# Will this change to a Trainium2 kernel pass its check?

The kernel runs 3 model parts in a row (starcoder3, gmlpb, pe) on the 8 cores of one Trainium2 chip. It is written with Tile and Bass and kept as a source tree under src/, which a build step joins into one file. The check builds it, runs it in the instruction-level simulator with the race detector on, and compares the outputs with a reference. The source before the change passes.

## The change

~~~diff
--- a/src/common/arena.py
+++ b/src/common/arena.py
@@ -8,8 +8,8 @@
     "mixed": 4,
     "beside": (5, 6, 7),
     "first_norm": (0, 1, 2, 3, 4),
-    "queries": (0, 1, 2, 3, 4, 5),
-    "rotation": (6, 7),
+    "queries": (2, 3, 4, 5, 6, 7),
+    "rotation": (0, 1),
     "turn_a": (1, 2, 3),
     "hidden": (0, 1, 2, 3, 4, 5),
     "sums_b": (6, 7),
--- a/src/common/attention.py
+++ b/src/common/attention.py
@@ -1,9 +1,9 @@
 from src.common.flip import flip
 from src.common.softmax import exponent, scale_rows
 class Tile:
-    def __init__(self, query, keys, masks, value, n, out, bank, last):
+    def __init__(self, query, keys, masks, value, n, out, bank, last, written=lambda: None):
         self.query, self.keys, self.masks, self.value, self.n = query, keys, masks, value, n
-        self.out, self.bank, self.last = out, bank, last
+        self.out, self.bank, self.last, self.written = out, bank, last, written
 class Attention:
     def __init__(self, k, scores, weights, turned, banks, small):
         self.k, self.scores, self.weights, self.turned, self.banks, self.small = k, scores, weights, turned, banks, small
@@ -13,6 +13,7 @@
         k, width, keys = self.k, 128 * tile.n, tile.keys()
         scores = k.bank(self.scores.take(k.PE))[:, 0:width]
         view = scores if len(keys.shape) == 2 else scores.rearrange("q (t c p) -> q t c p", c=8, p=16)
+        k.PE.wait(tile.written())
         last = k.pe.matmul(view, tile.query(), keys, start=True, stop=not tile.masks)
         for i, (at, mask) in enumerate(tile.masks):
             cols = scores[:, 128 * at : 128 * at + 128]
--- a/src/common/rope.py
+++ b/src/common/rope.py
@@ -7,7 +7,7 @@
         raw = k.mem[self.raws.take(k.ACT)][:, 0 : psum.shape[-1]]
         k.ACT.wait(ready)
         return raw, k.ACT.mark(k.act.activation(raw, psum, ACT.Identity, bias=bias, scale=scale))
-    def finish(self, out, raw, ready, cos, sin, view=lambda ap: ap):
+    def finish(self, out, raw, ready, cos, sin, view=lambda ap: ap, at=None):
         k, n = self.k, cos.shape[-1]
         bank = k.bank(self.banks.take(k.PE))[:, 0:n]
         k.PE.wait(ready)
@@ -21,6 +21,7 @@
         k.DVE.wait_own()
         self.banks.free(free)
         done = k.DVE.mark(k.dve.tensor_tensor(out, t1, t2, OP.add))
-        self.raws.free([turned, free], self.raws.at)
+        if at is not None:
+            self.raws.free([turned, free], at)
         return done
 
--- a/src/gmlpb/layer.py
+++ b/src/gmlpb/layer.py
@@ -20,13 +20,11 @@
 def block(k, b, x, meet, late):
     m = k.mem
     rows.stats(k, b, x)
-    k.rest.fill("gm_norm")
+    k.rest.fill(f"gm_norm{b}")
     rows.turn(k, b, x)
     meet.gather(m[f"gm_h{b}"][:], m["gm_h_own"][:], "R q b t -> S q b R t")
     rows.add_bias(k, b, x)
     k.rest.fill("gm_h")
-    if b == 0:
-        positions.constants(k, 1)
     features.gates(k, b)
     stats, all_ = m["gm_stats"][:].rearrange("p t s -> p (t s)"), m[f"gm_allstats{b}"][:]
     meet.gather(all_.rearrange("p c t s -> p c (t s)"), stats, "R p f -> S p R f")
@@ -34,7 +32,9 @@
     features.values(k, b)
     if b:
         enter.tables(k)
-    k.rest.fill("gm_stats")
+    else:
+        positions.constants(k, 1)
+    k.rest.fill(f"gm_stats{b}")
     features.normalize(k, b)
     features.mix(k, b)
     features.output(k, b)
--- a/src/pe/qkv.py
+++ b/src/pe/qkv.py
@@ -29,8 +29,7 @@
                 copied = k.ACT.mark(k.act.activation(value[:], psum, ACT.Identity, bias=k.vec("pe_b_v"), scale=1.0))
                 k.over(copied, 2)
         for name, raw, at, point in begun:
-            raws.at = at
-            rotation.finish(m[f"pe_{name}"][:], raw, point, cos, sin)
+            rotation.finish(m[f"pe_{name}"][:], raw, point, cos, sin, at=at)
         k.PE.wait(copied)
         view, turned = flip(k, 5, [value[:, P * i : P * i + P] for i in range(TILES)], m["ident"][:], P)
         k.ACT.wait(turned)
--- a/src/schedule.py
+++ b/src/schedule.py
@@ -15,7 +15,7 @@
     k.stream, k.side_stream = Stream(k, "sp", k.sp, 12), Stream(k, "act", k.act, 5)
     with k.tc.manual_schedule():
         program(k)
-GAPS = {"upA": 0, "low": 3, "gm_norm": 1, "gm_h": 3, "gm_stats": 2, "gm_parts": 2}
+GAPS = {"upA": 0, "low": 3, "gm_norm0": 2, "gm_norm1": 1, "gm_h": 3, "gm_stats0": 1, "gm_stats1": 2, "gm_parts": 2}
 GAPS |= {"pe_norm": 1, "pe_h": 5, "pe_qkv": 2, "pe_parts": 1, "pe_h2": 4}
 def program(k):
     k.rest = Rest(k, GAPS)
--- a/src/starcoder3/attend.py
+++ b/src/starcoder3/attend.py
@@ -4,10 +4,10 @@
 from src.common.parts import Parts
 from src.common.weave import run as run_woven
 from src.common.weave import weave
-from src.starcoder3.config import COLS, HEADS, P, TILES, WINDOW_TILES
+from src.starcoder3.config import A, B, COLS, HEADS, P, TILES, WINDOW_TILES
 OUT = BANKS["mixed"]
-def query_tile(k, t, head):
-    m, first = k.mem, max(0, t - WINDOW_TILES + 1)
+def query_tile(k, t, head, ready):
+    m, first, chunk = k.mem, max(0, t - WINDOW_TILES + 1), A if t < B.first else B
     n, bank = t - first + 1, OUT
     return Tile(
         query=lambda: m["sc_q"][:, head, P * t : P * t + P],
@@ -18,24 +18,26 @@
         out=lambda: k.bank(bank)[:, P * head : P * head + P],
         bank=bank,
         last=head == HEADS - 1,
+        written=lambda: [ready[head, chunk], ready["k", chunk]],
     )
 def project(k, parts, t, j, ready=None):
     m, cols = k.mem, slice(512 * j, 512 * j + 512)
     pairs = [(m["sc_mix"][:, h, P * t : P * t + P], m[f"sc_wo{h}"][:, cols]) for h in range(HEADS)]
     parts.group(f"sc_part{t}", m[f"sc_part{t}"][:, cols], pairs, ready)
 class Woven:
-    def __init__(self, k):
-        self.k, self.extra = k, []
+    def __init__(self, k, queries):
+        self.k, self.extra, self.queries = k, [], queries
         weights, turned = Ring([f"sc_p{i}" for i in range(3)]), Ring([f"sc_pT{i}" for i in range(3)])
         self.att = Attention(k, Ring(BANKS["scores"]), weights, turned, Ring(BANKS["turned"]), k.mem["small"])
+        queries.rotation.banks = self.att.banks
         self.banks = Ring(BANKS["beside"])
         self.parts = Parts(k, self.banks)
-        steps = [query_tile(k, t, head) for t in range(TILES) for head in range(HEADS)]
+        steps = [query_tile(k, t, head, queries.ready) for t in range(TILES) for head in range(HEADS)]
         self.it = weave(k, self.att, steps, HEADS, self.mixed_out, self.pieces)
     def pieces(self, i):
         late = i - HEADS - 2
         if late < 0:
-            return []
+            return self.queries.jobs(i, self.banks)
         t, first = late // HEADS, 2 * (late % HEADS)
         work = [lambda mixed, j=j: project(self.k, self.parts, t, j, mixed[t]) for j in (first, first + 1)]
         return work + [self.extra.pop(0) for _ in range(min(2, len(self.extra)))]
--- a/src/starcoder3/layer.py
+++ b/src/starcoder3/layer.py
@@ -14,7 +14,7 @@
 from src.starcoder3.config import A, B, COLS, LAST, TILES, UP_BLOCKS
 def first_loads(k):
     k.stream.send(loads.rows(k))
-    k.side_stream.send([loads.affine(k), loads.vectors(k), loads.rotation(k), loads.bias_kv(k)])
+    k.side_stream.send([loads.affine(k)])
     k.stream.send([load for g in range(4) for load in loads.w_kv(k, g)])
     k.stream.send([loads.w_q(k, g) for g in range(4)], max_dma_last_dim=768)
 def other_vectors(k):
@@ -28,6 +28,7 @@
         table(k, ACT.Exp)
         warm(k, 28, "start")
         ln1.affine(k)
+        k.side_stream.send([loads.bias_kv(k), loads.vectors(k), loads.rotation(k)])
         ln1.run(k)
         ln1.send(k, meet)
         kv.run(k)
@@ -40,10 +41,11 @@
     other_vectors(k)
     for c in (A, B):
         residual.add_bias(k, c, "b_o")
-    q.run(k)
+    k.queries = q.Queries(k)
+    k.queries.run()
     k.stream.send([loads.w_up(k, 3)])
 def attention(k):
-    m, woven = k.mem, attend.Woven(k)
+    m, woven = k.mem, attend.Woven(k, k.queries)
     outs = [m[f"sc_recv{t}"][:] for t in range(TILES)] + [m[f"sc_h2{c.name}{half}"][:] for c in (A, B) for half in range(2)]
     with meeting(k, outs) as meet:
         woven.run("sc_att0", 11)
--- a/src/starcoder3/ln1.py
+++ b/src/starcoder3/ln1.py
@@ -33,7 +33,7 @@
         k.ACT.mark(k.act.copy(out, view.rearrange("p j (i g) -> p i g j", g=PIECES)))
 def vectors(k):
     with section(k, "sc_vectors"):
-        turn_vectors(k, 0, 4, scaled=[("sc_b_q", SCALE)])
+        turn_vectors(k, 0, 5, scaled=[("sc_b_q", SCALE)])
 def send(k, meet):
     for g in range(len(GROUPS)):
         meet.gather_turned(k.mem[f"sc_h{g}"][:], k.mem[f"sc_h_own{g}"])
@@ -41,12 +41,12 @@
     m = k.mem
     with section(k, "sc_tables"):
         for i, name in enumerate(("sc_cos", "sc_sin")):
-            view = k.bank16(4 + i)[:, 0:TOKENS].rearrange("d (j p) -> d j p", p=P)
+            view = k.bank16(i)[:, 0:TOKENS].rearrange("d (j p) -> d j p", p=P)
             for half in range(2):
                 for j in range(TILES):
                     block = m["sc_rot_raw"][:, i, j, :]
                     turned = k.pe.transpose(view[64 * half : 64 * half + 64, j, :], block, m["ident"][:])
             k.ACT.wait(k.PE.mark(turned))
             out = m[name][:].rearrange("d (p j) -> d j p", p=P)
-            k.over(k.ACT.mark(k.act.copy(out, view)), name, 4 + i)
+            k.over(k.ACT.mark(k.act.copy(out, view)), name, i)
 
--- a/src/starcoder3/plan.py
+++ b/src/starcoder3/plan.py
@@ -23,7 +23,8 @@
     at("sc_n2A", [A.rows, WIDTH], BF16, RB, ("sc_collectA", "sc_collectA"))
     at("sc_n2B", [48, WIDTH], BF16, RB + SLOT, ("sc_collectA", "sc_upA"))
     for t in range(TILES):
-        at(f"sc_part{t}", [128, WIDTH], BF16, RB + SLOT * t, ("sc_att", "sc_att" if t < 2 else "sc_collectA"))
+        part = ("sc_collectA" if t == 4 else "sc_att", "sc_att" if t < 2 else "sc_collectA")
+        at(f"sc_part{t}", [128, WIDTH], BF16, RB + SLOT * t, part)
         at(f"sc_recv{t}", [128, WIDTH], BF16, RC + SLOT * t, ("sc_att", "sc_collectA"))
         at(f"sc_low_part{t}", [128, 512], BF16, RB + SLOT * t, ("sc_upB", "gm_0"))
         at(f"sc_low_recv{t}", [128, 512], BF16, RC + SLOT * t, ("sc_upA", "gm_0"))
@@ -59,7 +60,6 @@
     at("sc_v_dup", [ROWS, 8, 128], BF16, RC + 3 * SLOT, ("start", "sc_kv"))
     at("sc_rot_raw", [128, 2, TILES, 64], BF16, RC + 3 * SLOT + 2048, ("start", "sc_ln1"))
     at("vec_rows0", [128, 128], BF16, RC + 3 * SLOT + 4608, ("start", "sc_q"))
-    at("sc_k_raw", [128, 8, ROWS], BF16, RC + 4 * SLOT, ("start", "sc_q"))
 def attention(at, places):
     s = places["att"]
     at("sc_q", [128, HEADS, TOKENS], BF16, s, ("sc_q", "sc_att"))
@@ -68,10 +68,12 @@
     for i in range(3):
         at(f"sc_p{i}", [128, 512], BF16, s + 6400 + 1024 * i, ("sc_att", "sc_att"))
         at(f"sc_pT{i}", [128, 512], BF16, s + 9472 + 1024 * i, ("sc_att", "sc_att"))
-        at(f"sc_raw{i}", [128, 384], BF16, s + 6400 + 768 * i, ("sc_q", "sc_q"))
+    for i in range(3):
+        at(f"sc_raw{i}", [128, 384], BF16, RB + 4 * SLOT + 768 * i, ("sc_q", "sc_att"))
     for i in range(4):
-        at(f"sc_turn{i}", [128, 384], BF16, s + 8704 + 768 * i, ("sc_q", "sc_q"))
+        at(f"sc_turn{i}", [128, 384], BF16, RB + 4 * SLOT + 2304 + 768 * i, ("sc_q", "sc_att"))
+    at("sc_k_raw", [128, 8, ROWS], BF16, places["bias0"] + 1024, ("start", "sc_att"))
     at("sc_mix", [128, HEADS, TOKENS], BF16, places["mix"], ("sc_att", "sc_collectA"))
-    at("sc_cos", [128, TOKENS], BF16, places["h2own"], ("start", "sc_q"))
-    at("sc_sin", [128, TOKENS], BF16, places["h2own"] + 1280, ("start", "sc_q"))
+    at("sc_cos", [128, TOKENS], BF16, places["h2own"], ("start", "sc_att"))
+    at("sc_sin", [128, TOKENS], BF16, places["h2own"] + 1280, ("start", "sc_att"))
 
--- a/src/starcoder3/q.py
+++ b/src/starcoder3/q.py
@@ -2,41 +2,59 @@
 from src.common.order import Ring, section
 from src.common.rope import Rotation
 from src.common.rows import by_tile, natural
-from src.starcoder3.config import CHUNKS, GROUPS, HEADS, KT, LAST, P, SCALE
-def group(k, pair, g):
-    m, (head, c, bank) = k.mem, pair
-    out, first = by_tile(k.bank(bank)[:, 0 : c.size]), sum(GROUPS[:g])
+from src.starcoder3.config import A, B, CHUNKS, GROUPS, HEADS, KT, LAST, P, SCALE
+def bank_of(head, chunk):
+    return BANKS["queries"][head + HEADS * CHUNKS.index(chunk)]
+def group(k, head, c, g):
+    m = k.mem
+    out, first = by_tile(k.bank(bank_of(head, c))[:, 0 : c.size]), sum(GROUPS[:g])
     for i in range(GROUPS[g]):
         kt = first + i
         w = m[f"sc_wq{kt // 6}"][:, kt % 6, P * head : P * head + P]
         moving = natural(m[f"sc_h{g}"][:, :, i, :], c.first, c.n)
         product = k.pe.matmul(out, w, moving, start=kt == 0, stop=kt == KT - 1)
     return k.PE.mark(product)
-def run(k):
-    m = k.mem
-    with section(k, "sc_q"):
-        pairs = [(head, c, BANKS["queries"][2 * head + i]) for head in range(HEADS) for i, c in enumerate(CHUNKS)]
-        for g in range(LAST):
-            for pair in pairs:
-                group(k, pair, g)
-        raws, banks = Ring([f"sc_raw{i}" for i in range(3)]), Ring(BANKS["rotation"])
-        rotation = Rotation(k, "half_turn", raws, [f"sc_turn{i}" for i in range(4)], banks)
-        for c in CHUNKS:
-            raw, cols = natural(m["sc_k_raw"][:], c.first, c.n), c.cols
-            rotation.finish(m["sc_kT"][:, cols], raw, None, m["sc_cos"][:, cols], m["sc_sin"][:, cols], by_tile)
-        begun = None
-        for pair in pairs + [None]:
-            if pair:
-                head, c, bank = pair
-                ready, psum = group(k, pair, LAST), k.bank(bank)[:, 0 : c.size]
-            if begun:
-                (h, b), (raw, at, point) = begun
-                raws.at = at
-                out = m["sc_q"][:, h, b.cols]
-                rotation.finish(out, raw, point, m["sc_cos"][:, b.cols], m["sc_sin"][:, b.cols])
-            if pair:
-                raw, point = rotation.start(psum, ready, k.vec("sc_b_q", head), SCALE)
-                begun = (head, c), (raw, raws.at, point)
-                k.over(point, bank)
-        banks.over(k)
+class Queries:
+    def __init__(self, k):
+        self.k, self.raws, self.begun = k, Ring([f"sc_raw{i}" for i in range(3)]), []
+        self.rotation = Rotation(k, "half_turn", self.raws, [f"sc_turn{i}" for i in range(4)], Ring(BANKS["rotation"]))
+        self.ready = {}
+    def start(self, head, c):
+        k, ready = self.k, group(self.k, head, c, LAST)
+        psum = k.bank(bank_of(head, c))[:, 0 : c.size]
+        raw, point = self.rotation.start(psum, ready, k.vec("sc_b_q", head), SCALE)
+        self.begun.append((head, c, raw, self.raws.at, point))
+        return point
+    def finish(self):
+        m, (head, c, raw, at, point) = self.k.mem, self.begun.pop(0)
+        out, cos, sin = m["sc_q"][:, head, c.cols], m["sc_cos"][:, c.cols], m["sc_sin"][:, c.cols]
+        self.ready[head, c] = self.rotation.finish(out, raw, point, cos, sin, at=at)
+    def keys(self, c):
+        m = self.k.mem
+        raw, out, cos, sin = natural(m["sc_k_raw"][:], c.first, c.n), m["sc_kT"], m["sc_cos"], m["sc_sin"]
+        self.ready["k", c] = self.rotation.finish(out[:, c.cols], raw, None, cos[:, c.cols], sin[:, c.cols], by_tile)
+    def run(self):
+        k = self.k
+        with section(k, "sc_q"):
+            for g in range(LAST):
+                for c in CHUNKS:
+                    for head in range(HEADS):
+                        group(k, head, c, g)
+            for head in range(HEADS):
+                k.over(self.start(head, A), bank_of(head, A))
+                if head:
+                    self.finish()
+            self.keys(A)
+            self.finish()
+            self.rotation.banks.over(k)
+    def jobs(self, i, banks):
+        def start(mixed):
+            banks.free(self.start(i, B), at=i)
+        def finish(mixed):
+            self.finish()
+        def keys(mixed):
+            self.keys(B)
+        if i < HEADS:
+            return [start, finish] if i else [start]
+        return [finish, keys] if i == HEADS else []
 
~~~

## Review

The diff moves sc_k_raw to places["bias0"] + 1024 and sc_raw and sc_turn to RB + 4 * SLOT in src/starcoder3/plan.py, and lengthens sc_cos and sc_sin at places["h2own"] into sc_att. Which tiles occupy those bytes, from which section until which, and what are SLOT, RB and the places?

~~~text
$ cat -n src/starcoder3/plan.py | sed -n '1,80p'
1	from src.common.kern import BF16, F32
2	from src.starcoder3.config import A, B, CHUNKS, COLS, GROUPS, HALF, HEADS, KT, P, PIECE, PIECES, ROWS, TILES, TOKENS, UP_BLOCKS, WIDTH
3	SLOT = 6144
4	RA, RB, RC, RD, RE, RF, S = 0, 31232, 61952, 92672, 129536, 147968, 166400
5	def place(k, s):
6	    at = k.mem.place
7	    weights(at)
8	    first_norm(at)
9	    for i, c in enumerate(CHUNKS):
10	        at(f"sc_x1{c.name}", [c.rows, WIDTH], BF16, s + 6144 * i, ("start", "end"))
11	    s += 12288
12	    at("sc_bias_kv", [1, 512], BF16, s, ("start", "sc_kv"))
13	    places = {"bias0": s, "att": s + 4096, "mix": s + 16640, "h2own": s + 20480, "end": s + 24320}
14	    attention(at, places)
15	    for h in range(2):
16	        at(f"sc_h2A_own{h}", [128, HALF, A.rows], BF16, places["bias0"] + 2048 + 768 * h, ("sc_collectA", "sc_upA"))
17	        own = places["end"] + 3200 if h else places["h2own"] + 2560
18	        at(f"sc_h2B_own{h}", [128, HALF, B.rows], BF16, own, ("sc_collectA", "sc_upA"))
19	        at(f"sc_h2A{h}", [128, 8, HALF, A.rows], BF16, RA + 6400 * h, ("sc_collectA", "sc_upA"))
20	        at(f"sc_h2B{h}", [128, 8, HALF, B.rows], BF16, RA + 12800 + 9216 * h, ("sc_collectA", "sc_upB"))
21	    at("sc_hidA", [128, UP_BLOCKS, 256], BF16, places["att"], ("sc_upA", "gm_1"))
22	    at("sc_hidB", [128, UP_BLOCKS, 384], BF16, places["att"] + 3072, ("sc_upA", "pe_in"))
23	    at("sc_n2A", [A.rows, WIDTH], BF16, RB, ("sc_collectA", "sc_collectA"))
24	    at("sc_n2B", [48, WIDTH], BF16, RB + SLOT, ("sc_collectA", "sc_upA"))
25	    for t in range(TILES):
26	        at(f"sc_part{t}", [128, WIDTH], BF16, RB + SLOT * t, ("sc_att", "sc_att" if t < 2 else "sc_collectA"))
27	        at(f"sc_recv{t}", [128, WIDTH], BF16, RC + SLOT * t, ("sc_att", "sc_collectA"))
28	        at(f"sc_low_part{t}", [128, 512], BF16, RB + SLOT * t, ("sc_upB", "gm_0"))
29	        at(f"sc_low_recv{t}", [128, 512], BF16, RC + SLOT * t, ("sc_upA", "gm_0"))
30	        at(f"sc_high_part{t}", [128, 512 * (COLS - 1)], BF16, RB + SLOT * t + 1024, ("gm_0", "pe_in"))
31	        at(f"sc_high_recv{t}", [128, 512 * (COLS - 1)], BF16, RD + 5120 * t, ("gm_0", "end"))
32	    at("sc_affine", [128, 4, KT], F32, places["end"] + 2560, ("start", "sc_upA"))
33	    at("vec_rows1", [128, 128], BF16, places["end"] + 2944, ("start", "sc_upA"))
34	    at("sc_affine_raw", [4 * PIECES, P * PIECE], BF16, RC + 4 * SLOT + 1280, ("start", "sc_ln1"))
35	    at("sc_y0", [ROWS, 512], BF16, places["end"], ("gm_0", "end"))
36	    return places
37	def weights(at):
38	    for g in range(4):
39	        at(f"sc_wk{g}", [128, 6, 256], BF16, RB + SLOT * g, ("start", "sc_kv"))
40	        at(f"sc_wv{g}", [128, 6, 256], BF16, RB + SLOT * g + 3072, ("start", "sc_kv"))
41	        at(f"sc_wq{g}", [128, 6, 384], BF16, RE + 4608 * g, ("start", "sc_q"))
42	        at(f"sc_wup{g}", [128, 6, 768], BF16, RD + 9216 * g, ("sc_att" if g == 3 else "start", "sc_upB"))
43	    for h in range(HEADS):
44	        at(f"sc_wo{h}", [128, WIDTH], BF16, RF + SLOT * h, ("start", "sc_collectA"))
45	    for b in range(UP_BLOCKS):
46	        base, first = (RE, "sc_att") if b < 3 else (RF, "sc_upA")
47	        at(f"sc_wdown{b}", [128, WIDTH], BF16, base + SLOT * (b % 3), (first, "gm_1"))
48	def first_norm(at):
49	    at("sc_x_0", [ROWS, WIDTH // 2], BF16, RC, ("start", "sc_ln1"))
50	    at("sc_x_1", [ROWS, WIDTH // 2], BF16, RB + 4 * SLOT, ("start", "sc_ln1"))
51	    at("sc_n", [ROWS, WIDTH], BF16, RC + SLOT, ("start", "sc_ln1"))
52	    own, slots = RC + 2 * SLOT, (RA, RA + 6400, RA + 12800, RA + 22016, RD + 27648)
53	    for g, n in enumerate(GROUPS):
54	        at(f"sc_h_own{g}", [128, n, ROWS], BF16, own, ("start", "sc_kv"))
55	        at(f"sc_h{g}", [128, 8, n, ROWS], BF16, slots[g], ("start", "sc_q"))
56	        own += 160 * n
57	    at("sc_k_rows", [ROWS, 256], BF16, RC + 2 * SLOT + 3840, ("start", "sc_kv"))
58	    at("sc_k_dup", [128, 8, ROWS], BF16, RC + 2 * SLOT + 4352, ("start", "sc_kv"))
59	    at("sc_v_dup", [ROWS, 8, 128], BF16, RC + 3 * SLOT, ("start", "sc_kv"))
60	    at("sc_rot_raw", [128, 2, TILES, 64], BF16, RC + 3 * SLOT + 2048, ("start", "sc_ln1"))
61	    at("vec_rows0", [128, 128], BF16, RC + 3 * SLOT + 4608, ("start", "sc_q"))
62	    at("sc_k_raw", [128, 8, ROWS], BF16, RC + 4 * SLOT, ("start", "sc_q"))
63	def attention(at, places):
64	    s = places["att"]
65	    at("sc_q", [128, HEADS, TOKENS], BF16, s, ("sc_q", "sc_att"))
66	    at("sc_kT", [128, TOKENS], BF16, s + 3840, ("sc_q", "sc_att"))
67	    at("sc_v", [128, TILES, 128], BF16, s + 5120, ("sc_kv", "sc_att"))
68	    for i in range(3):
69	        at(f"sc_p{i}", [128, 512], BF16, s + 6400 + 1024 * i, ("sc_att", "sc_att"))
70	        at(f"sc_pT{i}", [128, 512], BF16, s + 9472 + 1024 * i, ("sc_att", "sc_att"))
71	        at(f"sc_raw{i}", [128, 384], BF16, s + 6400 + 768 * i, ("sc_q", "sc_q"))
72	    for i in range(4):
73	        at(f"sc_turn{i}", [128, 384], BF16, s + 8704 + 768 * i, ("sc_q", "sc_q"))
74	    at("sc_mix", [128, HEADS, TOKENS], BF16, places["mix"], ("sc_att", "sc_collectA"))
75	    at("sc_cos", [128, TOKENS], BF16, places["h2own"], ("start", "sc_q"))
76	    at("sc_sin", [128, TOKENS], BF16, places["h2own"] + 1280, ("start", "sc_q"))
~~~

Those lines place sc_h4 at RD + 27648, where sc_wup3 (RD + 9216 * 3) begins in sc_att, and sc_wdown0 to sc_wdown2 over the sc_wq tiles from sc_att on. Hazards: chunk B's last group now reads sc_h4 and sc_wq3 while attention runs; sc_raw and sc_turn share bytes with sc_part4; sc_k_raw moves to bias0 + 1024; banks change hands. Where does src/starcoder3/layer.py, a file of the diff, issue the sc_wup3 and sc_wdown loads, vectors and sections?

~~~text
$ cat -n src/starcoder3/layer.py | sed -n '1,80p'
1	from src.common.arena import BANKS
2	from src.common.exchange import meeting
3	from src.common.order import Ring, section
4	from src.common.parts import Parts
5	from src.common.kern import ACT
6	from src.common.setup import table, warm
7	from src.gmlpb import layer as gm_layer
8	from src.gmlpb import loads as gm_loads
9	from src.gmlpb import positions as gm_positions
10	from src.gmlpb.config import BLOCKS as GM_BLOCKS
11	from src.gmlpb.config import OWN as GM_OWN
12	from src.pe import loads as pe_loads
13	from src.starcoder3 import attend, down, kv, ln1, loads, q, residual, up
14	from src.starcoder3.config import A, B, COLS, LAST, TILES, UP_BLOCKS
15	def first_loads(k):
16	    k.stream.send(loads.rows(k))
17	    k.side_stream.send([loads.affine(k), loads.vectors(k), loads.rotation(k), loads.bias_kv(k)])
18	    k.stream.send([load for g in range(4) for load in loads.w_kv(k, g)])
19	    k.stream.send([loads.w_q(k, g) for g in range(4)], max_dma_last_dim=768)
20	def other_vectors(k):
21	    name, dmas = k.vec.loads(1, gm_loads.vectors(k) + pe_loads.vectors(k))
22	    dmas += k.vec.own_loads(1, gm_loads.own_vectors(k), GM_BLOCKS, GM_OWN)
23	    k.stream.send([(name, dmas)] + gm_loads.biases(k))
24	def queries(k):
25	    m = k.mem
26	    outs = [m[f"sc_h{g}"][:] for g in range(LAST + 1)] + [m["sc_k_raw"][:], m["sc_v"][:]]
27	    with meeting(k, outs, refills=False) as meet:
28	        table(k, ACT.Exp)
29	        warm(k, 28, "start")
30	        ln1.affine(k)
31	        ln1.run(k)
32	        ln1.send(k, meet)
33	        kv.run(k)
34	        kv.send(k, meet)
35	        ln1.vectors(k)
36	        ln1.tables(k)
37	    k.stream.hold([f"sc_h{LAST}"])
38	    k.stream.send(loads.residual(k))
39	    k.stream.send([loads.w_o(k, h) for h in range(3)] + [loads.w_up(k, g) for g in range(3)])
40	    other_vectors(k)
41	    for c in (A, B):
42	        residual.add_bias(k, c, "b_o")
43	    q.run(k)
44	    k.stream.send([loads.w_up(k, 3)])
45	def attention(k):
46	    m, woven = k.mem, attend.Woven(k)
47	    outs = [m[f"sc_recv{t}"][:] for t in range(TILES)] + [m[f"sc_h2{c.name}{half}"][:] for c in (A, B) for half in range(2)]
48	    with meeting(k, outs) as meet:
49	        woven.run("sc_att0", 11)
50	        attend.send(k, meet, [0, 1])
51	        def sum_piece(mixed, j):
52	            residual.collect_piece(k, A, j, woven.banks)
53	        woven.run("sc_att1", 2)
54	        woven.extra = [lambda mixed, j=j: sum_piece(mixed, j) for j in range(COLS)]
55	        woven.parts.evacuate_by(("act",))
56	        woven.run("sc_att2", 1)
57	        attend.send(k, meet, [2])
58	        k.stream.hold(["sc_recv2"])
59	        k.stream.send([loads.w_down(k, b) for b in range(3)])
60	        woven.run("sc_att3", 2)
61	        residual.norm(k, A)
62	        woven.run("sc_att4", 1)
63	        parts = Parts(k, Ring(BANKS["rest"]), ("act",))
64	        def last_pieces(half):
65	            attend.project(k, parts, TILES - 1, half)
66	            parts.banks.over(k)
67	        residual.turn_and_send(k, A, meet, BANKS["turn_a"], last_pieces)
68	        with section(k, "sc_att5"):
69	            for j in range(2, COLS):
70	                attend.project(k, parts, TILES - 1, j)
71	            parts.banks.over(k)
72	        attend.send(k, meet, range(3, TILES))
73	        residual.add_bias(k, A, "b_down")
74	        gm_layer.vectors(k)
75	        up.blocks(k, A, 0)
76	        sum_b(k)
77	        up.blocks(k, A, 1, range(3))
78	        residual.turn_and_send(k, B, meet, BANKS["turn_b"])
79	        up.blocks(k, A, 1, range(3, UP_BLOCKS))
80	        residual.add_bias(k, B, "b_down")
~~~

Line 44 sends sc_wup3 right after the queries step, before attention; sc_wdown0 to sc_wdown2 follow at line 59. Chunk B's last groups now come after line 44 in program order. Which files define the placement, stream, ring, section, over, weave and wait code that the diff and the files printed so far use (Stream, Ring, section, over, place, weave, mark, take, free, hold)?

~~~text
$ grep -rnE '^class |def (place|over|section|table|hold|send|wait|mark|free|take|weave|run|fill|wait_own|meeting|vec|own_loads|loads|turn_vectors|jobs|switch|flip|needs|group|evacuate_by|by_tile|natural)\b' src/common
src/common/flip.py:2:def flip(k, bank, blocks, ident, width):
src/common/parts.py:1:class Parts:
src/common/parts.py:5:    def evacuate_by(self, engines):
src/common/parts.py:9:    def group(self, name, out, pairs, ready=None):
src/common/kern.py:9:class Engine:
src/common/kern.py:20:class Kern:
src/common/kern.py:41:    def over(self, points, *names):
src/common/arena.py:20:class Placed:
src/common/arena.py:26:class Arena:
src/common/arena.py:32:    def place(self, name, shape, dtype, offset, life):
src/common/stream.py:1:class Stream:
src/common/stream.py:6:    def hold(self, names):
src/common/stream.py:13:    def send(self, loads, **how):
src/common/order.py:2:class Line:
src/common/order.py:6:    def mark(self, instruction):
src/common/order.py:10:    def wait(self, *points):
src/common/order.py:16:    def wait_own(self):
src/common/order.py:18:class Ring:
src/common/order.py:21:    def take(self, writer):
src/common/order.py:26:    def free(self, points, at=None):
src/common/order.py:28:    def over(self, k):
src/common/order.py:33:def section(k, name):
src/common/setup.py:6:def place(k, offset):
src/common/setup.py:31:def turn_vectors(k, page, bank, scaled=()):
src/common/setup.py:41:def table(k, function):
src/common/rows.py:7:def natural(by_core, first, n):
src/common/rows.py:10:def by_tile(flat):
src/common/weave.py:2:def weave(k, att, steps, heads, mixed_out, pieces, act_turns=lambda i: i % 3 == 2):
src/common/weave.py:26:def run(k, name, att, banks, iterations, it, mix):
src/common/root.py:2:class Output:
src/common/root.py:6:    def send(self, meet):
src/common/root.py:12:class LastOutput:
src/common/root.py:15:    def send(self, meet, i):
src/common/rope.py:2:class Rotation:
src/common/vectors.py:2:class Vectors:
src/common/vectors.py:5:    def loads(self, page, names):
src/common/vectors.py:15:    def own_loads(self, page, names, blocks, own):
src/common/attention.py:3:class Tile:
src/common/attention.py:7:class Attention:
src/common/attention.py:57:    def over(self):
(43 lines in all)
~~~

The grep shows Arena, Placed and place in src/common/arena.py, Stream in stream.py, Ring and section in order.py. What does Arena do when a life ends, when an owner is replaced, and when a dead tile is read?

~~~text
$ cat -n src/common/arena.py | sed -n '1,80p'
1	import math
2	from concourse import mybir
3	from src.stages import WHEN
4	SLAB = 207 * 1024
5	BANKS = {
6	    "scores": (0, 1),
7	    "turned": (2, 3),
8	    "mixed": 4,
9	    "beside": (5, 6, 7),
10	    "first_norm": (0, 1, 2, 3, 4),
11	    "queries": (0, 1, 2, 3, 4, 5),
12	    "rotation": (6, 7),
13	    "turn_a": (1, 2, 3),
14	    "hidden": (0, 1, 2, 3, 4, 5),
15	    "sums_b": (6, 7),
16	    "turn_b": (0, 1, 6, 7),
17	    "low": (4, 5, 6),
18	    "rest": (6, 7),
19	}
20	class Placed:
21	    def __init__(self, name, handle, touch):
22	        self.name, self.handle, self.touch, self.shape = name, handle, touch, handle.shape
23	    def __getitem__(self, key):
24	        self.touch(self.name, self.handle)
25	        return self.handle[key]
26	class Arena:
27	    def __init__(self, nc, touch):
28	        self.nc, self.touch = nc, touch
29	        self.base = -(-nc.sbuf_base // 32) * 32
30	        nc.alloc_sbuf_tensor("arena", [128, SLAB], mybir.dt.uint8)
31	        self.placed, self.tensors = [], {}
32	    def place(self, name, shape, dtype, offset, life):
33	        size, life = math.prod(shape[1:]) * mybir.dt.size(dtype), (WHEN[life[0]], WHEN[life[1]])
34	        assert offset % 32 == 0 and offset + size <= SLAB, (name, offset, size)
35	        for other, at, length, lives in self.placed:
36	            apart = at + length <= offset or offset + size <= at or lives[1] < life[0] or life[1] < lives[0]
37	            assert apart, f"{name} {offset, size, life} meets {other} {at, length, lives}"
38	        self.placed.append((name, offset, size, life))
39	        handle = self.nc.alloc_sbuf_tensor_at(name, list(shape), dtype, offset=self.base + offset)
40	        self.tensors[name] = Placed(name, handle, self.touch)
41	    def __getitem__(self, name):
42	        return self.tensors[name]
~~~

Arena lines 32 to 37 assert that lives overlapping in bytes be apart by WHEN from src.stages, and each index calls touch at line 24. Chunk B reads sc_h4 and sc_wq3 (lives to sc_q) in sc_att; whether touch refuses such a read is not shown yet. What do touch, over and bank do in src/common/kern.py, and how do its engines relate to line order?

~~~text
$ cat -n src/common/kern.py | sed -n '1,80p'
1	from concourse import mybir
2	from src.common.arena import Arena
3	from src.common.order import Line
4	BF16, F32 = mybir.dt.bfloat16, mybir.dt.float32
5	OP, ACT = mybir.AluOpType, mybir.ActivationFunctionType
6	AX = mybir.AxisListType
7	CORES = 8
8	EVERYONE = [list(range(CORES))]
9	class Engine:
10	    def __init__(self, k, engine, line):
11	        self.k, self.engine, self.line = k, engine, line
12	    def __getattr__(self, name):
13	        method = getattr(self.engine, name)
14	        def call(*args, **kwargs):
15	            for operand in (*args, *kwargs.values()):
16	                if hasattr(operand, "tensor"):
17	                    self.k.users.setdefault(operand.tensor.name, set()).add(self.line)
18	            return method(*args, **kwargs)
19	        return call
20	class Kern:
21	    def __init__(self, tc, ins, outs):
22	        self.tc, self.nc, self.ins, self.outs = tc, tc.nc, ins, outs
23	        nc = tc.nc
24	        self.pid = nc.sync.partition_id()
25	        self.section_id, self.touched, self.listed, self.users = 0, None, None, {}
26	        self.mem = Arena(nc, self.touch)
27	        self.banks = [nc.alloc_psum_tensor(f"bank{i}", [128, 512], F32) for i in range(8)]
28	        engines = (("pe", nc.tensor), ("act", nc.scalar), ("dve", nc.vector), ("pool", nc.gpsimd))
29	        self.lines = [Line(self, engine, name + "_line") for name, engine in engines]
30	        self.PE, self.ACT, self.DVE, self.POOL = self.lines
31	        self.pe, self.act, self.dve, self.pool = (Engine(self, line.engine, line) for line in self.lines)
32	        self.sp = nc.sync
33	    def touch(self, name, tensor):
34	        if self.touched is not None:
35	            self.touched[name] = tensor
36	    def ends(self, tensor):
37	        lines = self.users.get(tensor[:].tensor.name, ())
38	        if not lines or any(not line.count for line in lines):
39	            lines = self.lines
40	        return [(line, line.count) for line in lines if line.count]
41	    def over(self, points, *names):
42	        points = points if isinstance(points, list) else [points]
43	        if all(point[2] == self.section_id for point in points):
44	            for name in names:
45	                self.listed[name] = points
46	    def affine(self, name, tile):
47	        i = ("g_a", "b_a", "g_m", "b_m").index(name)
48	        return self.mem["sc_affine"][:, i, tile : tile + 1]
49	    def bank(self, i):
50	        self.touch(i, self.banks[i])
51	        return self.banks[i][:]
52	    def bank16(self, i):
53	        return self.bank(i).bitcast(BF16)
~~~

Lines 33 to 45 show that touch records and checks no life, and ends() at 36 to 40 returns the count reached at that moment by each user engine, or by all lines that have a count if there is no user or one of the users has no count. A later read of sc_h4 is thus not refused here. Does Stream.send in src/common/stream.py, found by the grep, take such counts when a load is sent or later, and what does hold block?

~~~text
$ cat -n src/common/stream.py | sed -n '1,40p'
1	class Stream:
2	    def __init__(self, k, name, engine, depth):
3	        self.k, self.name, self.engine, self.turn = k, name, engine, 0
4	        self.held = k.tc.alloc_semaphore(f"{name}_held")
5	        self.ring = [k.tc.alloc_semaphore(f"{name}{i}") for i in range(depth)]
6	    def hold(self, names):
7	        done = {}
8	        with self.k.tc.tile_critical(name=f"{self.name}_hold{self.turn}", done=done):
9	            tensors = [self.k.mem[x][:] for x in names]
10	            self.engine.keepalive_nop([self.engine.lower_ap(x) for x in tensors])
11	            self.engine.nop().then_inc(self.held, 1)
12	            done[(self.held, 1)] = tensors
13	    def send(self, loads, **how):
14	        assert len(loads) <= len(self.ring)
15	        done = {}
16	        with self.k.tc.tile_critical(name=f"{self.name}_{self.turn}", done=done):
17	            for name, dmas, *sources in loads:
18	                sem = self.ring[self.turn % len(self.ring)]
19	                self.turn += 1
20	                for out, in_ in dmas:
21	                    self.engine.dma_start(out=out, in_=in_, **how).then_inc(sem, 16)
22	                done[(sem, 16 * len(dmas))] = [self.k.mem[x][:] for x in (name, *sources)]
~~~

The kern.py lines show counts on Lines and a listed table for over, defined by src/common/order.py according to the earlier grep. How do mark, wait, Ring.take, Ring.free, Ring.over and section build these counts, and what does a section make others wait for when a tile or bank changes hands?

~~~text
$ cat -n src/common/order.py | sed -n '1,70p'
1	from contextlib import contextmanager
2	class Line:
3	    def __init__(self, k, engine, name):
4	        self.k, self.engine, self.count = k, engine, 0
5	        self.sem = k.tc.alloc_semaphore(name)
6	    def mark(self, instruction):
7	        instruction.then_inc(self.sem, 1)
8	        self.count += 1
9	        return self, self.count, self.k.section_id
10	    def wait(self, *points):
11	        for point in points:
12	            if isinstance(point, list):
13	                self.wait(*point)
14	            elif point and point[2] == self.k.section_id:
15	                self.engine.wait_ge(point[0].sem, point[1])
16	    def wait_own(self):
17	        self.engine.wait_ge(self.sem, self.count)
18	class Ring:
19	    def __init__(self, buffers):
20	        self.buffers, self.credit, self.turn, self.at = list(buffers), [None] * len(buffers), 0, 0
21	    def take(self, writer):
22	        self.at = self.turn % len(self.buffers)
23	        self.turn += 1
24	        writer.wait(self.credit[self.at])
25	        return self.buffers[self.at]
26	    def free(self, points, at=None):
27	        self.credit[self.at if at is None else at] = points
28	    def over(self, k):
29	        for name, points in zip(self.buffers, self.credit):
30	            if points:
31	                k.over(points, name)
32	@contextmanager
33	def section(k, name):
34	    k.section_id += 1
35	    for line in k.lines:
36	        line.count = 0
37	    k.touched, k.listed, k.users, done = {}, {}, {}, {}
38	    with k.tc.tile_critical(name=name, done=done):
39	        yield
40	        for name, tensor in k.touched.items():
41	            points = k.listed.get(name) or k.ends(tensor)
42	            for point in points:
43	                done.setdefault((point[0].sem, point[1]), []).append(tensor[:])
44	        for line in k.lines:
45	            if line.count:
46	                done.setdefault((line.sem, line.count), [])
47	    k.touched = k.listed = None
~~~

stream.py lines 13 to 22 show that send emits the DMA at its place in program order, inside a tile_critical and with no wait of its own; order.py line 14 ignores points from other sections, and lines 40 to 43 declare the touched tensors at a section's end. Whether sc_h4 exists rests on GROUPS and LAST: what are those values and WHEN, and which sizes follow?

~~~text
$ grep -rnE '^(GROUPS|LAST|KT|ROWS|HALF|P|WIDTH|HEADS|TILES|TOKENS|CHUNKS|A|B|A, B|COLS|WHEN|ORDER|SECTIONS|STAGES|KT, .*|[A-Z, ]+) = |"sc_att|def w_up|wup\{|WHEN' src
src/stages.py:1:STAGES = """start sc_ln1 sc_kv sc_q sc_att sc_collectA sc_upA sc_upB gm_0 gm_1
src/stages.py:3:WHEN = {name: i for i, name in enumerate(STAGES)}
src/starcoder3/config.py:1:P = 128
src/starcoder3/config.py:2:TOKENS, WIDTH, HIDDEN, CORES = 640, 3072, 6144, 8
src/starcoder3/config.py:3:HEADS, DIM = 3, 128
src/starcoder3/config.py:4:SCALE = 0.088388348
src/starcoder3/config.py:5:KT = WIDTH // P
src/starcoder3/config.py:8:PIECE = 6
src/starcoder3/config.py:9:PIECES = KT // PIECE
src/starcoder3/config.py:10:GROUPS = (5, 5, 5, 5, 4)
src/starcoder3/config.py:11:LAST = len(GROUPS) - 1
src/starcoder3/config.py:12:HALF = KT // 2
src/starcoder3/config.py:13:COLS = WIDTH // 512
src/starcoder3/config.py:14:ROWS = 16 * TILES
src/starcoder3/config.py:22:A, B = Chunk("A", 0, 2), Chunk("B", 2, 3)
src/starcoder3/config.py:23:CHUNKS = (A, B)
src/starcoder3/layer.py:49:        woven.run("sc_att0", 11)
src/starcoder3/layer.py:53:        woven.run("sc_att1", 2)
src/starcoder3/layer.py:56:        woven.run("sc_att2", 1)
src/starcoder3/layer.py:60:        woven.run("sc_att3", 2)
src/starcoder3/layer.py:62:        woven.run("sc_att4", 1)
src/starcoder3/layer.py:68:        with section(k, "sc_att5"):
src/starcoder3/kv.py:4:PSUM, TURNED = 6, 7
src/starcoder3/plan.py:3:SLOT = 6144
src/starcoder3/plan.py:4:RA, RB, RC, RD, RE, RF, S = 0, 31232, 61952, 92672, 129536, 147968, 166400
src/starcoder3/plan.py:26:        at(f"sc_part{t}", [128, WIDTH], BF16, RB + SLOT * t, ("sc_att", "sc_att" if t < 2 else "sc_collectA"))
src/starcoder3/plan.py:27:        at(f"sc_recv{t}", [128, WIDTH], BF16, RC + SLOT * t, ("sc_att", "sc_collectA"))
src/starcoder3/plan.py:42:        at(f"sc_wup{g}", [128, 6, 768], BF16, RD + 9216 * g, ("sc_att" if g == 3 else "start", "sc_upB"))
src/starcoder3/plan.py:46:        base, first = (RE, "sc_att") if b < 3 else (RF, "sc_upA")
src/starcoder3/plan.py:65:    at("sc_q", [128, HEADS, TOKENS], BF16, s, ("sc_q", "sc_att"))
src/starcoder3/plan.py:66:    at("sc_kT", [128, TOKENS], BF16, s + 3840, ("sc_q", "sc_att"))
src/starcoder3/plan.py:67:    at("sc_v", [128, TILES, 128], BF16, s + 5120, ("sc_kv", "sc_att"))
src/starcoder3/plan.py:69:        at(f"sc_p{i}", [128, 512], BF16, s + 6400 + 1024 * i, ("sc_att", "sc_att"))
src/starcoder3/plan.py:70:        at(f"sc_pT{i}", [128, 512], BF16, s + 9472 + 1024 * i, ("sc_att", "sc_att"))
src/starcoder3/plan.py:74:    at("sc_mix", [128, HEADS, TOKENS], BF16, places["mix"], ("sc_att", "sc_collectA"))
src/starcoder3/rest.py:7:PIECES = COLS - 1
src/starcoder3/up.py:11:        w = m[f"sc_wup{kt // 6}"][:, kt % 6, P * b : P * b + P]
src/starcoder3/loads.py:29:def w_up(k, g):
src/starcoder3/loads.py:30:    return whole(k, f"sc_wup{g}", piece(k.ins["starcoder3_w_up"], g))
src/starcoder3/attend.py:8:OUT = BANKS["mixed"]
(74 lines in all)
~~~

GROUPS is (5, 5, 5, 5, 4) and LAST is 4, so sc_h4 exists with 8 * 4 * 80 * 2 = 5120 bytes (WIDTH 3072, TILES 640 / 128 = 5, ROWS 80) inside sc_wup3's 6 * 768 * 2 = 9216. Does src/common/weave.py, listed by the earlier grep, run the diff's jobs for iterations 0 to 3 inside section sc_att0, after line 44's send?

~~~text
$ cat -n src/common/weave.py | sed -n '1,50p'
1	from src.common.order import section
2	def weave(k, att, steps, heads, mixed_out, pieces, act_turns=lambda i: i % 3 == 2):
3	    mixed, n = {}, len(steps)
4	    for i in range(n + 2):
5	        work = list(pieces(i))
6	        for following in ([steps[0]] if i == 0 else []) + steps[i + 1 : i + 2]:
7	            att.begin(following)
8	        if i < n:
9	            att.middle(steps[i])
10	        for piece in work[: len(work) // 2]:
11	            piece(mixed)
12	        if 0 < i <= n:
13	            att.turn(steps[i - 1], act_turns(i))
14	        for piece in work[len(work) // 2 :]:
15	            piece(mixed)
16	        if i > 1:
17	            before = steps[i - 2]
18	            done = att.product(before)
19	            if before.last:
20	                u = (i - 2) // heads
21	                out, psum = mixed_out(u)
22	                k.ACT.wait(done)
23	                mixed[u] = att.out_credit[before.bank] = k.ACT.mark(k.act.copy(out, psum))
24	        yield i
25	    return mixed
26	def run(k, name, att, banks, iterations, it, mix):
27	    with section(k, name):
28	        for _ in range(iterations):
29	            next(it)
30	        att.over()
31	        banks.over(k)
32	        ends = [(line, line.count, k.section_id) for line in (k.PE, k.ACT) if line.count]
33	        k.over(ends, mix, *(bank for bank in att.outs if bank in k.touched))
~~~

order.py line 38 and stream.py line 16 leave cross-section ordering to tile_critical, and the arena places overlapping tensors through alloc_sbuf_tensor_at. Where in lib/ does Tile or the simulator handle a tensor placed over another one: ordering by bytes, and a report when a read meets bytes another tensor has since written?

~~~text
$ grep -rnE 'alloc_sbuf_tensor_at|another tensor|stale|overwritten|uninit|unwritten|clobber|overlap' lib/concourse
(library or docs, not printed)
~~~

weave.py lines 4 to 15 and 26 to 29 run the jobs within the section's iterations, after the send in program order. The lib grep stopped at 40 of 202 lines, pointing to tile_rust.pyi lines 941 and 1104, and settled nothing on overlaid tensors. Does docs/ say how tile_critical orders overlapping tensors, and whether the simulator reports a read of another tensor's bytes?

~~~text
$ grep -rnE 'tile_critical|alloc_sbuf_tensor_at|other tensor|another tensor|another tile|unwritten|uninitiali|same bytes|overlapping' docs
(library or docs, not printed)
~~~

The grep pointed to docs/trainium-docs/programming-models/02-tile.md, line 154 (on aliases: tensors that alloc_sbuf_tensor_at puts on the same memory under differing names) and line 64 (on tiles that share memory inside a loop). Do lines 112 to 170 of that page say how such reads of aliases are ordered around sections with done, and whether a stale alias read is reported?

~~~text
$ cat -n docs/trainium-docs/programming-models/02-tile.md | sed -n '112,172p'
(library or docs, not printed)
~~~

02-tile.md answers the ordering question: for sections with done=, alloc_sbuf_tensor_at aliases (differing names, shared memory) are ordered at a body's edges and outside bodies as if they were overlapping uses of a single tensor, and a body instruction waits for earlier work on its tensors. Those lines do not show whether a stale alias read is reported. sc_h4 at RD + 27648 is 92672 + 27648 = 120320 to 125440, inside sc_wup3's 120320 to 129536. Does the check report a bad read of sc_h4?

## Verdict

1. The change moves chunk B's last group of the query projection (q.py, Queries.start in jobs 0 to 2) from section sc_q into sc_att0. weave.py lines 4 to 15 and 26 to 29 run it there. 2. That group reads sc_h4 (LAST is 4, config.py lines 10 and 11). plan.py lines 52 to 55 put sc_h4 at RD + 27648 with life to sc_q; line 42 puts sc_wup3 at RD + 9216 * 3, the same 27648, from sc_att. 3. Before, the reads of sc_h4 by the query projection ended in q.run, ahead of the sc_wup3 send at layer.py line 44. Now that send stands between sc_q and sc_att0. 4. Arena lines 32 to 37 check placement and declared lives, not the reads, and touch (kern.py lines 33 to 35) checks no life, so neither refuses it. At the edges of sections with done=, aliases under differing names are ordered as overlapping uses of a single tensor would be (02-tile.md lines 153 and 154): the load follows sc_q, the matmuls follow the load. So neither race nor cycle: they read w_up's bytes under sc_h4's name. 5. sc_wq3 shares bytes with sc_wdown2, but its load is at line 59, after sc_att0: closed. 6. sc_raw and sc_turn end at RB + 4 * SLOT + 5376, below 6144, and sc_part4 begins in sc_collectA: placement closed. sc_k_raw spans bias0 + 1024 to 2304, clear of sc_bias_kv (1024 bytes) and att at 4096: closed against those. 7. Open: bank credits in Attention, the vectors' bank 5, side-stream order, GAPS. These weigh less. The stale read weighs most; likely reported as a bad read rather than wrong values.

Forecast: bad read.

## The check

~~~text
tile_stack_starcoder3_gmlpb_pe.py: 50 modules, 1889 lines
E   concourse.bass_interp.WorkerFailure: Worker process crashed during simulation: 1 (exit code 1), 2 (exit code 1), 3 (exit code 1), 4 (exit code 1), 5 (exit code 1), 6 (exit code 1), 7 (exit code 1), 8 (exit code 1)
E   Worker 1 raised RuntimeError: Attempt to read data for sbuf tensor timed_kernel/sc_h4_146 (id: 57) accessed memory that's potentially conflicting with
E     - timed_kernel/sc_wup3_124 (debug: Some(OpDebugInfo(OpDebugInfoData { op_name: None, tensorizer_id: None, filename: Some("tile_stack_starcoder3_gmlpb_pe.py"), lineno: Some(46), bass_funcname: Some("common_arena__Arena.place"), kernel_name: Some("test_tile_stack_starcoder3_gmlpb_pe:timed_kernel"), 
E    [len(self.mem_ids) = 233]
E   caused by RuntimeError: in instruction I-960: OpDebugInfo(OpDebugInfoData { op_name: None, tensorizer_id: None, filename: Some("tile_stack_starcoder3_gmlpb_pe.py"), lineno: Some(116), bass_funcname: Some("common_kern__Engine.__getattr__.<locals>.call"), kernel_name: Some("test_tile_stack_starcoder3_gmlpb_pe:timed_kernel"), 
E   (The other workers' errors are in this exception's `raised`, and on stderr.)
1 failed
~~~

## Finding the cause

The run stopped on a read of sc_h4 that met bytes written through sc_wup3, so the answer to the last question is yes. With this placement, the sc_wup3 load has to follow chunk B's last groups, which read sc_h4. Which lines of src/ name w_up, sc_wup, sc_h{...} or stream.send and hold, so that moving the load past sc_att0 can be checked against each user?

~~~text
$ grep -rnE 'w_up\(|sc_wup|sc_h\{|stream\.send|stream\.hold|sc_wq|sc_k_raw' src
src/starcoder3/layer.py:16:    k.stream.send(loads.rows(k))
src/starcoder3/layer.py:17:    k.side_stream.send([loads.affine(k)])
src/starcoder3/layer.py:18:    k.stream.send([load for g in range(4) for load in loads.w_kv(k, g)])
src/starcoder3/layer.py:19:    k.stream.send([loads.w_q(k, g) for g in range(4)], max_dma_last_dim=768)
src/starcoder3/layer.py:23:    k.stream.send([(name, dmas)] + gm_loads.biases(k))
src/starcoder3/layer.py:26:    outs = [m[f"sc_h{g}"][:] for g in range(LAST + 1)] + [m["sc_k_raw"][:], m["sc_v"][:]]
src/starcoder3/layer.py:31:        k.side_stream.send([loads.bias_kv(k), loads.vectors(k), loads.rotation(k)])
src/starcoder3/layer.py:38:    k.stream.hold([f"sc_h{LAST}"])
src/starcoder3/layer.py:39:    k.stream.send(loads.residual(k))
src/starcoder3/layer.py:40:    k.stream.send([loads.w_o(k, h) for h in range(3)] + [loads.w_up(k, g) for g in range(3)])
src/starcoder3/layer.py:46:    k.stream.send([loads.w_up(k, 3)])
src/starcoder3/layer.py:60:        k.stream.hold(["sc_recv2"])
src/starcoder3/layer.py:61:        k.stream.send([loads.w_down(k, b) for b in range(3)])
src/starcoder3/layer.py:83:    k.stream.hold(["sc_recv4"])
src/starcoder3/layer.py:84:    k.stream.send([loads.w_down(k, b) for b in range(3, UP_BLOCKS)])
src/starcoder3/kv.py:31:    meet.scatter(m["sc_k_raw"][:], m["sc_k_dup"][:].rearrange("q s t -> q (s t)"), "R q (S t) -> S q R t")
src/starcoder3/q.py:13:        w = m[f"sc_wq{kt // 6}"][:, kt % 6, P * head : P * head + P]
src/starcoder3/q.py:14:        moving = natural(m[f"sc_h{g}"][:, :, i, :], c.first, c.n)
src/starcoder3/q.py:34:        raw, out, cos, sin = natural(m["sc_k_raw"][:], c.first, c.n), m["sc_kT"], m["sc_cos"], m["sc_sin"]
src/starcoder3/plan.py:42:        at(f"sc_wq{g}", [128, 6, 384], BF16, RE + 4608 * g, ("start", "sc_q"))
src/starcoder3/plan.py:43:        at(f"sc_wup{g}", [128, 6, 768], BF16, RD + 9216 * g, ("sc_att" if g == 3 else "start", "sc_upB"))
src/starcoder3/plan.py:56:        at(f"sc_h{g}", [128, 8, n, ROWS], BF16, slots[g], ("start", "sc_q"))
src/starcoder3/plan.py:75:    at("sc_k_raw", [128, 8, ROWS], BF16, places["bias0"] + 1024, ("start", "sc_att"))
src/starcoder3/up.py:11:        w = m[f"sc_wup{kt // 6}"][:, kt % 6, P * b : P * b + P]
src/starcoder3/loads.py:28:    return whole(k, f"sc_wq{g}", piece(k.ins["starcoder3_w_q"], g))
src/starcoder3/loads.py:29:def w_up(k, g):
src/starcoder3/loads.py:30:    return whole(k, f"sc_wup{g}", piece(k.ins["starcoder3_w_up"], g))
src/starcoder3/ln1.py:39:        meet.gather_turned(k.mem[f"sc_h{g}"][:], k.mem[f"sc_h_own{g}"])
src/pe/layer.py:11:    k.stream.send([loads.tables(k), loads.w_qkv(k), loads.weights(k, "o")])
src/pe/layer.py:13:    k.stream.send([loads.repeated(k, "pe_scales", ("ls_a", "ls_m")), loads.repeated(k, "pe_bias", ("b_o", "b_down"))])
src/pe/layer.py:14:    k.stream.send([loads.weights(k, "up"), loads.weights(k, "down")])
src/gmlpb/layer.py:15:        k.stream.send(loads.w_in(k, b) + loads.w_out(k, b) + [loads.positions(k, b)])
src/gmlpb/layer.py:16:    k.stream.send(loads.late_biases(k))
~~~

The import at layer.py line 2 leads to meeting in src/common/exchange.py, which wraps the attention sections. Does meeting allow a stream load between sc_att0 and attend.send?

~~~text
$ cat -n src/common/exchange.py | sed -n '1,80p'
1	from contextlib import contextmanager
2	from concourse import bass, mybir
3	from concourse.libnrt import PhysicalAddress, get_dma_mask_from_physical, logical_to_physical_core_id
4	from src.common.kern import CORES, EVERYONE
5	class Meeting:
6	    def __init__(self, k, cc, refills):
7	        self.k, self.cc, self.turn, self.sources = k, cc, 0, []
8	        self.local = None if refills else cc.sems[-1]
9	    def to_root(self, out, pieces):
10	        sem = self.cc.sems[self.turn]
11	        self.turn += 1
12	        for arm in self.k.tc.SwitchCoreId([mybir.EngineType.Pool]):
13	            rank = arm.logical % CORES
14	            places = [logical_to_physical_core_id(arm.logical - rank + r, arm.node_id_4) for r in range(CORES)]
15	            root = PhysicalAddress.from_phys(places[0], node_id=arm.node_id_4)
16	            masks = [get_dma_mask_from_physical(place, places[0]) for place in places]
17	            moves = []
18	            for piece, rows in pieces:
19	                moves.append(([bass.Src(rows)], [bass.Dst(piece(rank), rid=root.rid, pnc=root.pnc, write_sem=sem.sem)]))
20	            self.cc.remote_dma_fused([bass.RemoteDMATransfer(dma_engine_mask=masks[rank], pieces=moves)])
21	            if rank == 0:
22	                self.cc.wait_inc(sem, sum(bin(mask).count("1") for mask in masks), acquire=[out])
23	    def exchange(self, out, mine, source=None, **pattern):
24	        sem = self.cc.sems[self.turn]
25	        self.turn += 1
26	        n = self.cc.remote_dma_broadcast_einops(out, mine, remote_sem=sem, local_sem=self.local, **pattern)
27	        self.sources.append(mine if source is None else source)
28	        self.cc.wait_inc(sem, n, acquire=[out])
29	    def over(self):
30	        if self.local:
31	            n = len(self.sources) * self.k.nc.gpsimd.remote_dma_broadcast_local_sem_inc
32	            self.cc.wait_inc(self.local, n, acquire_for_writing=self.sources)
33	    def gather(self, out, mine, pattern):
34	        self.exchange(out, mine, repeat=pattern)
35	    def scatter(self, out, mine, pattern, source=None):
36	        self.exchange(out, mine, source, rearrange=pattern)
37	    def gather_turned(self, all_, own):
38	        self.gather(all_.rearrange("q c b t -> q c (b t)"), own[:].rearrange("q b t -> q (b t)"), "R q f -> S q R f")
39	    def scatter_rows(self, received, parts):
40	        self.scatter(received, parts, "R (S p) f -> S (R p) f")
41	@contextmanager
42	def meeting(k, outs, stream=None, n=None, refills=True):
43	    n = n or len(outs)
44	    with k.tc.collective(replica_groups=EVERYONE, shared_outs=outs, sems=n + (not refills), stream=stream) as cc:
45	        one = Meeting(k, cc, refills)
46	        yield one
47	        assert one.turn == n, "a semaphore of the meeting is not used"
48	        one.over()
~~~

The diff's hunk in src/starcoder3/attend.py changes Woven and the jobs of iterations 0 to 3. In the changed file, how do run, mixed_out and send stand around sc_att0?

~~~text
$ cat -n src/starcoder3/attend.py | sed -n '1,70p'
1	from src.common.arena import BANKS
2	from src.common.attention import Attention, Tile
3	from src.common.order import Ring
4	from src.common.parts import Parts
5	from src.common.weave import run as run_woven
6	from src.common.weave import weave
7	from src.starcoder3.config import A, B, COLS, HEADS, P, TILES, WINDOW_TILES
8	OUT = BANKS["mixed"]
9	def query_tile(k, t, head, ready):
10	    m, first, chunk = k.mem, max(0, t - WINDOW_TILES + 1), A if t < B.first else B
11	    n, bank = t - first + 1, OUT
12	    return Tile(
13	        query=lambda: m["sc_q"][:, head, P * t : P * t + P],
14	        keys=lambda: m["sc_kT"][:, P * first : P * t + P],
15	        masks=[(n - 1, "causal")] + ([(0, "window")] if n == WINDOW_TILES else []),
16	        value=lambda j: m["sc_v"][:, first + j, :],
17	        n=n,
18	        out=lambda: k.bank(bank)[:, P * head : P * head + P],
19	        bank=bank,
20	        last=head == HEADS - 1,
21	        written=lambda: [ready[head, chunk], ready["k", chunk]],
22	    )
23	def project(k, parts, t, j, ready=None):
24	    m, cols = k.mem, slice(512 * j, 512 * j + 512)
25	    pairs = [(m["sc_mix"][:, h, P * t : P * t + P], m[f"sc_wo{h}"][:, cols]) for h in range(HEADS)]
26	    parts.group(f"sc_part{t}", m[f"sc_part{t}"][:, cols], pairs, ready)
27	class Woven:
28	    def __init__(self, k, queries):
29	        self.k, self.extra, self.queries = k, [], queries
30	        weights, turned = Ring([f"sc_p{i}" for i in range(3)]), Ring([f"sc_pT{i}" for i in range(3)])
31	        self.att = Attention(k, Ring(BANKS["scores"]), weights, turned, Ring(BANKS["turned"]), k.mem["small"])
32	        queries.rotation.banks = self.att.banks
33	        self.banks = Ring(BANKS["beside"])
34	        self.parts = Parts(k, self.banks)
35	        steps = [query_tile(k, t, head, queries.ready) for t in range(TILES) for head in range(HEADS)]
36	        self.it = weave(k, self.att, steps, HEADS, self.mixed_out, self.pieces)
37	    def pieces(self, i):
38	        late = i - HEADS - 2
39	        if late < 0:
40	            return self.queries.jobs(i, self.banks)
41	        t, first = late // HEADS, 2 * (late % HEADS)
42	        work = [lambda mixed, j=j: project(self.k, self.parts, t, j, mixed[t]) for j in (first, first + 1)]
43	        return work + [self.extra.pop(0) for _ in range(min(2, len(self.extra)))]
44	    def mixed_out(self, t):
45	        psum = self.k.bank(OUT)[:, 0 : P * HEADS].rearrange("q (h t) -> q h t", h=HEADS)
46	        return self.k.mem["sc_mix"][:, :, P * t : P * t + P], psum
47	    def run(self, name, iterations):
48	        run_woven(self.k, name, self.att, self.banks, iterations, self.it, "sc_mix")
49	def send(k, meet, tiles):
50	    for t in tiles:
51	        meet.scatter_rows(k.mem[f"sc_recv{t}"][:], k.mem[f"sc_part{t}"][:])
52	assert COLS == 6
~~~

The diff adds k.PE.wait(tile.written()) to src/common/attention.py and lets the rotation share att.banks. In the changed file, how do begin, turn, product and over take and free the turned banks, and can a rotation's take or free disturb their credits?

~~~text
$ cat -n src/common/attention.py | sed -n '1,70p'
1	from src.common.flip import flip
2	from src.common.softmax import exponent, scale_rows
3	class Tile:
4	    def __init__(self, query, keys, masks, value, n, out, bank, last, written=lambda: None):
5	        self.query, self.keys, self.masks, self.value, self.n = query, keys, masks, value, n
6	        self.out, self.bank, self.last, self.written = out, bank, last, written
7	class Attention:
8	    def __init__(self, k, scores, weights, turned, banks, small):
9	        self.k, self.scores, self.weights, self.turned, self.banks, self.small = k, scores, weights, turned, banks, small
10	        self.count, self.out_credit, self.last = 0, {}, {}
11	        self.outs = set()
12	    def begin(self, tile):
13	        k, width, keys = self.k, 128 * tile.n, tile.keys()
14	        scores = k.bank(self.scores.take(k.PE))[:, 0:width]
15	        view = scores if len(keys.shape) == 2 else scores.rearrange("q (t c p) -> q t c p", c=8, p=16)
16	        k.PE.wait(tile.written())
17	        last = k.pe.matmul(view, tile.query(), keys, start=True, stop=not tile.masks)
18	        for i, (at, mask) in enumerate(tile.masks):
19	            cols = scores[:, 128 * at : 128 * at + 128]
20	            last = k.pe.matmul(cols, k.mem["ident"][:], k.mem[mask][:], start=False, stop=i == len(tile.masks) - 1)
21	        tile.slot, at = self.count % len(self.weights.buffers), 2 * (self.count % 8)
22	        self.count += 1
23	        top, tile.total = self.small[:, at : at + 1], lambda: self.small[:, at + 1 : at + 2]
24	        free = self.weights.credit[tile.slot]
25	        tile.exp = exponent(k, self.p(tile), scores, top, tile.total(), k.PE.mark(last), free)
26	        self.scores.free(tile.exp)
27	        self.last[self.weights.buffers[tile.slot]] = tile.exp
28	    def p(self, tile):
29	        return self.k.mem[self.weights.buffers[tile.slot]][:, 0 : 128 * tile.n]
30	    def middle(self, tile):
31	        tile.scaled = scale_rows(self.k, self.p(tile), tile.total(), tile.exp)
32	        self.last[self.weights.buffers[tile.slot]] = tile.scaled
33	    def turn(self, tile, on_act):
34	        k, p = self.k, self.p(tile)
35	        bank = self.banks.take(k.PE)
36	        k.PE.wait(tile.scaled)
37	        blocks = [p[:, 128 * j : 128 * j + 128] for j in range(tile.n)]
38	        view, turned = flip(k, bank, blocks, k.mem["ident"][:], 128)
39	        self.weights.credit[tile.slot] = self.last[self.weights.buffers[tile.slot]] = turned
40	        line, copy = (k.ACT, k.act.copy) if on_act else (k.DVE, k.dve.tensor_copy)
41	        tile.turned = self.turned.take(line)
42	        tile.turned_at = self.turned.at
43	        line.wait(turned)
44	        tile.ready = line.mark(copy(self.pT(tile), view))
45	        self.banks.free(tile.ready)
46	        self.last[tile.turned] = tile.ready
47	    def pT(self, tile):
48	        return self.k.mem[tile.turned][:, 0 : 128 * tile.n].rearrange("p (n w) -> p n w", w=128)
49	    def product(self, tile):
50	        k, pT = self.k, self.pT(tile)
51	        k.PE.wait(tile.ready, self.out_credit.get(tile.bank))
52	        self.outs.add(tile.bank)
53	        for j in range(tile.n):
54	            last = k.pe.matmul(tile.out(), tile.value(j), pT[:, j, :], start=j == 0, stop=j == tile.n - 1)
55	        tile.done = k.PE.mark(last)
56	        self.turned.credit[tile.turned_at] = self.last[tile.turned] = tile.done
57	        return tile.done
58	    def over(self):
59	        self.scores.over(self.k)
60	        self.banks.over(self.k)
61	        for name, point in self.last.items():
62	            self.k.over(point, name)
~~~

The diff changes finish in src/common/rope.py so that raws are freed at an explicit index. In the changed file, do start and finish order the reuse of sc_raw and sc_turn on lines that hold inside sc_att0?

~~~text
$ cat -n src/common/rope.py | sed -n '1,40p'
1	from src.common.kern import ACT, OP
2	class Rotation:
3	    def __init__(self, k, turn, raws, temps, banks):
4	        self.k, self.turn, self.raws, self.temps, self.banks = k, turn, raws, temps, banks
5	    def start(self, psum, ready, bias, scale):
6	        k = self.k
7	        raw = k.mem[self.raws.take(k.ACT)][:, 0 : psum.shape[-1]]
8	        k.ACT.wait(ready)
9	        return raw, k.ACT.mark(k.act.activation(raw, psum, ACT.Identity, bias=bias, scale=scale))
10	    def finish(self, out, raw, ready, cos, sin, view=lambda ap: ap, at=None):
11	        k, n = self.k, cos.shape[-1]
12	        bank = k.bank(self.banks.take(k.PE))[:, 0:n]
13	        k.PE.wait(ready)
14	        turned = k.PE.mark(k.pe.matmul(view(bank), k.mem[self.turn][:], raw, start=True, stop=True))
15	        self.temps = self.temps[2:] + self.temps[:2]
16	        t1, t2 = (k.mem[self.temps[i]][:, 0:n] for i in range(2))
17	        k.DVE.wait(ready)
18	        k.DVE.mark(k.dve.tensor_tensor(view(t1), raw, view(cos), OP.mult))
19	        k.DVE.wait(turned)
20	        free = k.DVE.mark(k.dve.tensor_tensor(t2, bank, sin, OP.mult))
21	        k.DVE.wait_own()
22	        self.banks.free(free)
23	        done = k.DVE.mark(k.dve.tensor_tensor(out, t1, t2, OP.add))
24	        if at is not None:
25	            self.raws.free([turned, free], at)
26	        return done
~~~

attention.py lines 35 to 45 and rope.py lines 12 to 22 take and free a turned bank within one call, so credits stay in order; raws are freed at at, line 25. exchange.py shows no bar to a stream load in a meeting. Does sending sc_wup3 after sc_att0 cure the read of sc_h4?

The message names a read of sc_h4 whose bytes sc_wup3 last wrote. plan.py lines 43 and 56 of the changed file put both at RD + 27648. The change to q.py leaves group(LAST) of chunk B, which reads sc_h4 at q.py line 14, to Queries.jobs, and Woven.pieces (attend.py line 40) hands these jobs to weave, which runs the ones with that group in iterations 0 to 2 of sc_att0. layer.py line 46 still sends sc_wup3 straight after k.queries.run(), before sc_att0. The load thus comes after sc_q, and the matmuls of chunk B then follow the load and read w_up's bytes. The line that set it off is the new jobs code in q.py, with the send at line 46 left where it stood. The load belongs behind sc_att0.

~~~diff
--- a/src/starcoder3/layer.py
+++ b/src/starcoder3/layer.py
@@ -43,12 +43,12 @@
         residual.add_bias(k, c, "b_o")
     k.queries = q.Queries(k)
     k.queries.run()
-    k.stream.send([loads.w_up(k, 3)])
 def attention(k):
     m, woven = k.mem, attend.Woven(k, k.queries)
     outs = [m[f"sc_recv{t}"][:] for t in range(TILES)] + [m[f"sc_h2{c.name}{half}"][:] for c in (A, B) for half in range(2)]
     with meeting(k, outs) as meet:
         woven.run("sc_att0", 11)
+        k.stream.send([loads.w_up(k, 3)])
         attend.send(k, meet, [0, 1])
         def sum_piece(mixed, j):
             residual.collect_piece(k, A, j, woven.banks)
~~~

The check likely passes: sc_h4 is read by chunk B in sc_att0 before the sc_wup3 load overwrites it, the load waits for that section's users of sc_h4, and the up projection, which needs sc_wup3, comes after sc_att5. Chunk B's last group stays inside attention.

~~~text
tile_stack_starcoder3_gmlpb_pe.py: 50 modules, 1889 lines
Relative error of output 0 in the simulator: 5.286e-03
Relative error of output 1 in the simulator: 7.846e-03
Relative error of output 2 in the simulator: 8.315e-03
1 passed
~~~

The fix was run again with one part left out at a time (lines of the changed kernel):
- src/starcoder3/layer.py:46: needed; without it: E   concourse.bass_interp.WorkerFailure: Worker process crashed during simulation: 1 (exit code 1), 2 (exit code 1), 3 (exit code 1), 4 (exit code 1), 5 (exit code 1), 6 (exit code 1), 7 (exit code 1)
- src/starcoder3/layer.py:52: needed; without it: E   concourse.bass_interp.WorkerFailure: Worker process crashed during simulation: 1 (exit code 1), 2 (exit code 1), 3 (exit code 1), 4 (exit code 1), 5 (exit code 1), 6 (exit code 1), 7 (exit code 1)

## Why

In src/starcoder3/plan.py, sc_h4 and sc_wup3 both start at RD + 27648. The change to src/starcoder3/q.py moved chunk B's last group of the query projection, which reads sc_h4, out of section sc_q into jobs that src/common/weave.py runs in iterations 0 to 2 of sc_att0. The sc_wup3 load in src/starcoder3/layer.py still stood between those two sections, so the group met bytes last written through sc_wup3. The failed run's message names that pair. With the load sent after sc_att0 and nothing else altered, the check passed.

In these runs the kernel passed where the sc_wup3 load stood, in program order, behind the last section that reads sc_h4, and failed where it stood ahead of one.

Read before the verdict: src/starcoder3/plan.py:1-80, src/starcoder3/layer.py:1-80, src/common/arena.py:1-80, src/common/kern.py:1-80, src/common/stream.py:1-40, src/common/order.py:1-70, src/common/weave.py:1-50, docs/trainium-docs/programming-models/02-tile.md:112-172.
